# Will this change to a Trainium2 kernel pass its check?

The kernel runs 3 model parts in a row (gemma270, modernb, openelm) on the 8 cores of one Trainium2 chip. It is written with Tile and Bass and kept as a source tree under src/, which a build step joins into one file. The check builds it, runs it in the instruction-level simulator with the race detector on, and compares the outputs with a reference. The source before the change passes.

## The change

~~~diff
--- a/src/common/stream.py
+++ b/src/common/stream.py
@@ -1,8 +1,8 @@
 from src.common.arena import BF16
-RING, PIECE, WINDOW = 8, 2560, 6
+RING, PIECE, WINDOW = 10, 2560, 6
 class Load:
     def __init__(self, tensor, dst, src, span):
-        self.tensor, self.dst, self.src, self.span = tensor, dst, src, span
+        self.tensor, self.dst, self.src, self.span, self.sem = tensor, dst, src, span, None
         count, parts = dst.shape[1:3]
         size = (span.stop - span.start) // count
         step, cut = max(1, PIECE // size), -(-size // PIECE)
@@ -10,7 +10,7 @@
         self.pieces = [(slice(i, min(i + step, count)), part) for i in range(0, count, step) for part in cuts]
 class Stream:
     def __init__(self, k):
-        self.k, self.shelf, self.loads, self.sent, self.piece, self.live = k, k.arena.shelf["ring"], [], 0, 0, {}
+        self.k, self.shelf, self.loads, self.sent, self.turn, self.live = k, k.arena.shelf["ring"], [], 0, 0, {}
         self.sems = [k.tc.alloc_semaphore(f"stream{i}") for i in range(RING)]
     def plan(self, name, shape, src, rows=slice(None), view=None):
         size = 2
@@ -35,26 +35,29 @@
                 break
             self.sent += 1
         return out
-    def send(self, most=None, after=(), pieces=None):
+    def next(self):
+        self.turn += 1
+        return self.sems[self.turn % RING]
+    def send(self, most=None, after=(), pieces=None, window=WINDOW):
         nc, table, under_way = self.k.nc, {}, []
         todo = self.ready(most, pieces)
         if not todo:
             return
-        with self.k.tc.tile_critical(name=f"stream{self.piece}", done=table):
+        with self.k.tc.tile_critical(name=f"stream{self.turn}", done=table):
             if after:
                 nc.sync.clobber_nop([nc.sync.lower_ap(t[:]) for t in after])
+            last = {}
             for load, piece in todo:
-                if len(under_way) >= WINDOW:
-                    nc.sync.wait_ge(*under_way[-WINDOW])
-                sem = self.sems[self.piece % RING]
+                if len(under_way) >= window:
+                    nc.sync.wait_ge(*under_way[-window])
+                sem = load.sem = load.sem or self.next()
                 under_way.append((sem, 16 * sum(sem is other for other, _ in under_way) + 16))
                 nc.sync.dma_start(load.dst[:, *piece], load.src[:, *piece]).then_inc(sem, 16)
-                table[under_way[-1]] = [load.tensor[:]]
-                self.piece += 1
-            table[under_way[0]].extend(t[:] for t in after)
+                last[load] = under_way[-1]
+            table |= {point: [load.tensor[:]] for load, point in last.items()}
+            table[last[todo[0][0]]].extend(t[:] for t in after)
     def hold(self, *tensors):
-        sem, nc = self.sems[self.piece % RING], self.k.nc
-        self.piece += 1
+        sem, nc = self.next(), self.k.nc
         with self.k.tc.tile_critical(name="hold", done={(sem, 1): [t[:] for t in tensors]}):
             nc.sync.keepalive_nop([nc.sync.lower_ap(t[:]) for t in tensors]).then_inc(sem, 1)
     def end(self):
--- a/src/gemma/kv.py
+++ b/src/gemma/kv.py
@@ -5,35 +5,26 @@
 from src.gemma.config import CH, EPS, HALVES, KV
 ACT = mybir.ActivationFunctionType
 ALU = mybir.AluOpType
-def project(k, l, t, w):
+def make(k, l, t, w):
     nc, n, pl = k.nc, t.n, k.g
-    bk, bv = (k.arena.bank[i] for i in KV[t.g][:2])
-    with Section(k, f"g{l}_kv_{t.g.name}") as s:
-        pk, pv = wide(bk, [HALVES, n]), wide(bv, [256])[:n]
+    bk, bv, bs = (k.arena.bank[i] for i in KV[t.g])
+    pk, pv, total = wide(bk, [HALVES, n]), wide(bv, [256])[:n], wide(bs, [n])
+    with Section(k, "kv") as s:
         for e in range(HALVES):
             for ch in range(CH):
-                mm = nc.tensor.matmul(pk[:, e, :], w.k[:, ch, 128 * e : 128 * e + 128], t.h[:, ch, :], start=ch == 0, stop=ch == CH - 1)
-        s.wait(nc.scalar, s.pe(mm))
+                nc.tensor.matmul(pk[:, e, :], w.k[:, ch, 128 * e : 128 * e + 128], t.h[:, ch, :], start=ch == 0, stop=ch == CH - 1)
+        nc.scalar.activation(t.ksq[:], pk, ACT.Square)
         for ch in range(CH):
-            mm = nc.tensor.matmul(pv, t.h[:, ch, :], w.v[:, ch, :], start=ch == 0, stop=ch == CH - 1)
-        valued = s.pe(mm)
-        s.act(nc.scalar.activation(t.ksq[:], pk, ACT.Square))
+            if ch == 3:
+                summed = norms.sums(k, s, total, t.ksq)
+            nc.tensor.matmul(pv, t.h[:, ch, :], w.v[:, ch, :], start=ch == 0, stop=ch == CH - 1)
         for e in range(HALVES):
-            s.act(nc.scalar.activation(t.kg[:, e, :], pk[:, e, :], ACT.Copy, scale=pl.knorm.cols[:, e, l : l + 1]))
-        s.wait(nc.scalar, valued)
-        s.act(nc.scalar.activation(t.vs[:], pv, ACT.Copy))
-        s.ends(pe=[w.k, w.v, t.h, bk, bv], act=[bk, bv, t.ksq, t.kg, t.vs, pl.knorm.cols])
-def turn(k, l, t):
-    nc, n, c, bank = k.nc, t.n, k.c, k.arena.bank[KV[t.g][2]]
-    with Section(k, f"g{l}_kturn_{t.g.name}") as s:
-        total = wide(bank, [n])
-        rooted = norms.root(k, s, t.rk[:], total, c.eps(256, EPS), norms.sums(k, s, total, t.ksq))
-        s.dve(nc.vector.tensor_tensor(t.kt[:], t.kg[:], t.cos[:].unsqueeze(1).broadcast_to([128, HALVES, n]), ALU.mult))
+            nc.scalar.activation(t.kg[:, e, :], pk[:, e, :], ACT.Copy, scale=pl.knorm.cols[:, e, l : l + 1])
+        norms.root(k, s, t.rk[:], total, k.c.eps(256, EPS), summed)
+        nc.scalar.activation(t.vs[:], pv, ACT.Copy)
+        nc.vector.tensor_tensor(t.kt[:], t.kg[:], t.cos[:].unsqueeze(1).broadcast_to([128, HALVES, n]), ALU.mult)
         for e in range(HALVES):
-            turned = s.dve(nc.vector.tensor_tensor(t.ku[:, e, :], t.kg[:, 1 - e, :], t.sin[:, e, :], ALU.mult))
-        s.wait(nc.vector, turned)
-        turned = s.dve(nc.vector.tensor_tensor(t.kt[:], t.kt[:], t.ku[:], ALU.add))
-        s.wait(nc.vector, turned, rooted)
-        s.dve(nc.vector.tensor_tensor(t.ks[:], t.kt[:], t.rk[:].unsqueeze(1).broadcast_to([128, HALVES, n]), ALU.mult))
-        s.ends(pe=[t.ksq, c.ones, bank], act=[bank, t.rk, c.epsilon], dve=[t.kg, t.kt, t.ku, t.cos, t.sin, t.rk, t.ks])
+            nc.vector.tensor_tensor(t.ku[:, e, :], t.kg[:, 1 - e, :], t.sin[:, e, :], ALU.mult)
+        nc.vector.tensor_tensor(t.kt[:], t.kt[:], t.ku[:], ALU.add)
+        nc.vector.tensor_tensor(t.ks[:], t.kt[:], t.rk[:].unsqueeze(1).broadcast_to([128, HALVES, n]), ALU.mult)
 
--- a/src/gemma/order.py
+++ b/src/gemma/order.py
@@ -37,10 +37,9 @@
     a, b = (pl.tok[g] for g in GROUPS)
     if l == 0:
         with Flow(k, "g0_keys"):
-            kv.project(k, l, a, w)
             load.angles(k, a)
+            kv.make(k, l, a, w)
             load.enter(k, b)
-            kv.turn(k, l, a)
         send(k, l, a)
         load.mask(k)
     with Flow(k, f"g{l}_ask"):
@@ -48,10 +47,10 @@
         norm.root(k, b, ((ENTER[B][2], 0), DOWN[B][2])[l])
         norm.pre(k, b)
         query.project(k, l, a, w)
-        kv.project(k, l, b, w)
+        list(query.turn(k, a))
         if l == 0:
             load.angles(k, b)
-        kv.turn(k, l, b)
+        kv.make(k, l, b, w)
     send(k, l, b)
     k.stream.send(after=[b.ks, b.vs])
     if l == 1:
@@ -60,15 +59,14 @@
         query.project(k, l, b, w)
         attend(k, l, a, b, w)
         gated(k, l, a, b, w)
-    k.stream.free(w.k, w.v, w.q, w.o, *w.gate, *w.up)
-    k.stream.send((2, 4)[l])
+        down(k, l, a, b, w)
+    k.stream.free(w.k, w.v, w.q, w.o, *w.gate, *w.up, w.down)
     if l == 0:
+        k.stream.send(2, window=4)
         ahead.loads(k)
-    with Flow(k, f"g{l}_down"):
-        down(k, l, a, b, w)
-    k.stream.free(w.down)
-    if l == 0:
         send(k, 1, a)
+    else:
+        k.stream.send(4, window=4)
 def gated(k, l, a, b, w):
     nc, pl = k.nc, k.g
     norm.weigh(k, b, OUT[B][0], pl.norm[2 + l])
@@ -102,15 +100,16 @@
     else:
         hand.pick(k, a, 8, 32)
     proj.down(k, l, b, w, range(2, 5))
+    norm.weigh(k, b, DOWN[B][0], pl.norm[6 + l])
     if l == 0:
         norm.root(k, a, DOWN[A][2])
         norm.pre(k, a)
-    norm.weigh(k, b, DOWN[B][0], pl.norm[6 + l])
     norm.root(k, b, DOWN[B][1])
     if l == 0:
+        beat(k, 3, 2, 4)
         norm.post(k, b)
-        kv.project(k, 1, a, k.gw[1])
-        kv.turn(k, 1, a)
+        kv.make(k, 1, a, k.gw[1])
+        beat(k, 3, 4, 4)
     else:
         hand.pick_ahead(k, b, 40, 32)
         hand.hand(k, (5, 6))
@@ -127,13 +126,15 @@
     query.roots(k, l, a)
     score[0](), score[1]()
     query.roots(k, l, b)
-    score[4](A)
     top[0](), soft[0](), top[1](), soft[1]()
-    beat(k, 4, 4, 4)
+    asked = query.turn(k, b)
+    next(asked)
+    beat(k, 4, 5, 4)
     scale[0](), turn[0]()
-    beat(k, 4, 2, 4)
+    next(asked)
     scale[1](), turn[1]()
-    score[3](A), mix[0](), keep[0](), mix[1](), keep[1]()
+    next(asked)
+    score[4](A), mix[0](), keep[0](), score[3](A), mix[1](), keep[1]()
     score[4](B), score[3](B)
     top[4](), soft[4](), top[3](), soft[3]()
     if l:
--- a/src/gemma/query.py
+++ b/src/gemma/query.py
@@ -7,31 +7,26 @@
 ALU = mybir.AluOpType
 def project(k, l, t, w):
     nc, n, pl = k.nc, t.n, k.g
-    banks = [k.arena.bank[i] for i in QUERY[t.g]]
-    with Section(k, f"g{l}_query_{t.g.name}") as s:
-        for e in range(HALVES):
-            pq = wide(banks[e], [HEADS, n])
-            for h in range(HEADS):
-                at = 256 * h + 128 * e
-                for ch in range(CH):
-                    mm = nc.tensor.matmul(pq[:, h, :], w.q[:, ch, at : at + 128], t.h[:, ch, :], start=ch == 0, stop=ch == CH - 1)
-            asked = s.pe(mm)
-            s.wait(nc.scalar, asked)
-            gained = s.act(nc.scalar.activation(t.qg[:, e], pq, ACT.Copy, scale=pl.qnorm.cols[:, e, l : l + 1]))
-            s.act(nc.scalar.activation(t.qsq[:, e].rearrange("p b h a -> p h b a"), pq.rearrange("p h (b a) -> p h b a", a=32), ACT.Square))
-            s.wait(nc.vector, gained)
-            s.dve(nc.vector.tensor_tensor(t.qt[:, e], t.qg[:, e], t.cos[:].unsqueeze(1).broadcast_to([128, HEADS, n]), ALU.mult))
-        for e in range(HALVES):
-            turned = s.dve(nc.vector.tensor_tensor(t.qu[:, e], t.qg[:, 1 - e], t.sin[:, e, :].unsqueeze(1).broadcast_to([128, HEADS, n]), ALU.mult))
-        s.wait(nc.vector, turned)
-        for e in range(HALVES):
-            split = [a[:, e].rearrange("p h (b a) -> p h b a", a=32) for a in (t.qt, t.qu)]
-            s.dve(nc.vector.tensor_tensor(t.q[:, e].rearrange("p b h a -> p h b a"), *split, ALU.add))
-        s.ends(
-            pe=[w.q, t.h, *banks],
-            act=[*banks, t.qg, t.qsq, pl.qnorm.cols],
-            dve=[t.qg, t.cos, t.sin, t.qt, t.qu, t.q],
-        )
+    for e in range(HALVES):
+        pq = wide(k.arena.bank[QUERY[t.g][e]], [HEADS, n])
+        for h in range(HEADS):
+            at = 256 * h + 128 * e
+            for ch in range(CH):
+                nc.tensor.matmul(pq[:, h, :], w.q[:, ch, at : at + 128], t.h[:, ch, :], start=ch == 0, stop=ch == CH - 1)
+        nc.scalar.activation(t.qg[:, e], pq, ACT.Copy, scale=pl.qnorm.cols[:, e, l : l + 1])
+        nc.scalar.activation(t.qsq[:, e].rearrange("p b h a -> p h b a"), pq.rearrange("p h (b a) -> p h b a", a=32), ACT.Square)
+def turn(k, t):
+    nc, every = k.nc, [128, HEADS, t.n]
+    for e in range(HALVES):
+        nc.vector.tensor_tensor(t.qt[:, e], t.qg[:, e], t.cos[:].unsqueeze(1).broadcast_to(every), ALU.mult)
+    yield
+    for e in range(HALVES):
+        nc.vector.tensor_tensor(t.qu[:, e], t.qg[:, 1 - e], t.sin[:, e, :].unsqueeze(1).broadcast_to(every), ALU.mult)
+    yield
+    for e in range(HALVES):
+        split = [a[:, e].rearrange("p h (b a) -> p h b a", a=32) for a in (t.qt, t.qu)]
+        nc.vector.tensor_tensor(t.q[:, e].rearrange("p b h a -> p h b a"), *split, ALU.add)
+    yield
 def roots(k, l, t):
     nc, c, n, bank = k.nc, k.c, t.n, k.arena.bank[ROWS[t.g]]
     with Section(k, f"g{l}_roots_{t.g.name}") as s:
~~~

## Review

The change rewrites semaphore use in the weight stream, merges kv.project and kv.turn into kv.make, and takes the Section out of query.project, with query.turn split off. What does src/common/stream.py hold around send, hold, free and end, and how are ready loads chosen?

~~~text
$ cat -n src/common/stream.py | sed -n '1,80p'
1	from src.common.arena import BF16
2	RING, PIECE, WINDOW = 8, 2560, 6
3	class Load:
4	    def __init__(self, tensor, dst, src, span):
5	        self.tensor, self.dst, self.src, self.span = tensor, dst, src, span
6	        count, parts = dst.shape[1:3]
7	        size = (span.stop - span.start) // count
8	        step, cut = max(1, PIECE // size), -(-size // PIECE)
9	        cuts = [slice(parts * i // cut, parts * (i + 1) // cut) for i in range(cut)]
10	        self.pieces = [(slice(i, min(i + step, count)), part) for i in range(0, count, step) for part in cuts]
11	class Stream:
12	    def __init__(self, k):
13	        self.k, self.shelf, self.loads, self.sent, self.piece, self.live = k, k.arena.shelf["ring"], [], 0, 0, {}
14	        self.sems = [k.tc.alloc_semaphore(f"stream{i}") for i in range(RING)]
15	    def plan(self, name, shape, src, rows=slice(None), view=None):
16	        size = 2
17	        for n in shape[1:]:
18	            size *= n
19	        if self.shelf.at + size > self.shelf.end:
20	            self.shelf.reopen()
21	        first = self.shelf.at
22	        tensor = self.shelf.put(name, shape, BF16)
23	        self.loads.append(Load(tensor, view(tensor[:]) if view else tensor[rows], src, range(first, self.shelf.at)))
24	        return tensor
25	    def ready(self, most, pieces):
26	        out = []
27	        for load in self.loads[self.sent : self.sent + (most or len(self.loads))]:
28	            held = [other for name, other in self.live.items() if name != load.tensor.name]
29	            if any(load.span.start < other.stop and other.start < load.span.stop for other in held):
30	                break
31	            self.live[load.tensor.name] = load.span
32	            while load.pieces and len(out) != pieces:
33	                out.append((load, load.pieces.pop(0)))
34	            if load.pieces:
35	                break
36	            self.sent += 1
37	        return out
38	    def send(self, most=None, after=(), pieces=None):
39	        nc, table, under_way = self.k.nc, {}, []
40	        todo = self.ready(most, pieces)
41	        if not todo:
42	            return
43	        with self.k.tc.tile_critical(name=f"stream{self.piece}", done=table):
44	            if after:
45	                nc.sync.clobber_nop([nc.sync.lower_ap(t[:]) for t in after])
46	            for load, piece in todo:
47	                if len(under_way) >= WINDOW:
48	                    nc.sync.wait_ge(*under_way[-WINDOW])
49	                sem = self.sems[self.piece % RING]
50	                under_way.append((sem, 16 * sum(sem is other for other, _ in under_way) + 16))
51	                nc.sync.dma_start(load.dst[:, *piece], load.src[:, *piece]).then_inc(sem, 16)
52	                table[under_way[-1]] = [load.tensor[:]]
53	                self.piece += 1
54	            table[under_way[0]].extend(t[:] for t in after)
55	    def hold(self, *tensors):
56	        sem, nc = self.sems[self.piece % RING], self.k.nc
57	        self.piece += 1
58	        with self.k.tc.tile_critical(name="hold", done={(sem, 1): [t[:] for t in tensors]}):
59	            nc.sync.keepalive_nop([nc.sync.lower_ap(t[:]) for t in tensors]).then_inc(sem, 1)
60	    def end(self):
61	        assert self.sent == len(self.loads), f"not loaded: {[load.tensor.name for load in self.loads[self.sent :]]}"
62	    def free(self, *tensors):
63	        for tensor in tensors:
64	            del self.live[tensor.name]
65	def packed(matrix, rows=128):
66	    return matrix.rearrange("(p c) n -> p c n", p=rows)
67	def blocks(matrix, rows=128):
68	    return matrix.rearrange("(c p) n -> p c n", p=rows)
69	def groups(matrix, each, rows=128):
70	    return matrix.rearrange("(c p e) n -> p c e n", p=rows, e=each)
71	def grouped(each):
72	    return lambda t: t.rearrange("p (c e) n -> p c e n", e=each)
~~~

The stream chooses a new semaphore for each piece out of eight, so six pieces in flight never share one; the change gives all pieces of a load one semaphore. Which lines of src call send, hold, free or plan, and with what piece limits?

~~~text
$ grep -rnE 'stream\.(send|hold|free|end)|\bstream\b.*=|\.plan\(|plan\(' src
src/modernb/order.py:18:    k.stream.send(after=[k.m.hand])
src/modernb/order.py:45:    k.stream.free(w.k, w.q, w.v, w.o, w.gate, w.up, w.down)
src/modernb/order.py:46:    k.stream.send(5)
src/modernb/plan.py:43:        def plan(name, rows, cols, split=packed):
src/modernb/plan.py:44:            return k.stream.plan("m_w" + name, [P, rows // P, cols], split(k.ins["modernb_w_" + name][:, :]))
src/modernb/plan.py:45:        self.k, self.q, self.v = (plan(n, D, D) for n in "kqv")
src/modernb/plan.py:46:        self.o = plan("o", D, D, blocks)
src/modernb/plan.py:47:        self.gate, self.up = plan("gate", D, 1152), plan("up", D, 1152)
src/modernb/plan.py:48:        self.down = k.stream.plan("m_wdown", [P, HT, D], groups(k.ins["modernb_w_down"][:, :], EACH), view=grouped(EACH))
src/gemma/order.py:18:    k.stream.send(3)
src/gemma/order.py:56:    k.stream.send(after=[b.ks, b.vs])
src/gemma/order.py:63:    k.stream.free(w.k, w.v, w.q, w.o, *w.gate, *w.up)
src/gemma/order.py:64:    k.stream.send((2, 4)[l])
src/gemma/order.py:69:    k.stream.free(w.down)
src/gemma/plan.py:67:        def plan(name, rows, cols, each=None, first=0):
src/gemma/plan.py:71:            return k.stream.plan(name, shape, **split)
src/gemma/plan.py:72:        self.k, self.v, self.q = plan("k", D, 256), plan("v", D, 256), plan("q", D, 1024)
src/gemma/plan.py:73:        self.o = plan("o", 1024, D, HALVES)
src/gemma/plan.py:74:        halves = [[plan(name, D, 1024, first=first) for name in ("gate", "up")] for first in (0, 1024)]
src/gemma/plan.py:76:        self.down = plan("down", 2048, D, EACH)
src/common/stream.py:15:    def plan(self, name, shape, src, rows=slice(None), view=None):
src/common/stream.py:43:        with self.k.tc.tile_critical(name=f"stream{self.piece}", done=table):
src/openelm/order.py:12:    k.stream.free(k.kpast)
src/openelm/order.py:13:    k.stream.send(after=[k.m.rows])
src/openelm/order.py:28:    k.stream.hold(pl.every)
src/openelm/order.py:35:    k.stream.hold(pl.parts)
src/openelm/order.py:41:    k.stream.end()
src/openelm/plan.py:50:    return k.stream.plan("e_" + name, [P, PAIRS, KT * 64], src, rows=slice(first, first + ROWS))
src/openelm/plan.py:55:            return plan("e_w" + n, [P, CH, width], groups(ins["openelm_w_" + n][:, :], EACH), view=grouped(EACH))
src/openelm/plan.py:58:        self.o = plan("e_wo", [P, QT, D], blocks(ins["openelm_w_o"][:, :]))
src/openelm/plan.py:61:        self.down = plan("e_wdown", [P, HT - 1, D], blocks(down[: P * (HT - 1), :]))
src/openelm/plan.py:62:        self.down2 = plan("e_wdown2", [P, 1, D], blocks(down[HIDDEN - P :, :]))
src/kernel.py:13:        self.stream = Stream(self)
~~~

What do the pages on the chip and on Tile say about several transfers that increment one semaphore, and about races on semaphores?

~~~text
$ grep -rnE '[Ss]emaphore.*(race|order|DMA|dma|queue|reset|clear)|(race|DMA|dma|queue).*semaphore' docs
(library or docs, not printed)
~~~

The grep pointed to docs/trainium-docs/engines/05-dma-engines.md lines 147 to 152: transfers in flight that share a semaphore can meet an intermediate wait early. What exactly does the page say of a window wait on a shared semaphore?

~~~text
$ cat -n docs/trainium-docs/engines/05-dma-engines.md | sed -n '127,175p'
(library or docs, not printed)
~~~

The page at line 152 says plainly that intermediate waits on a semaphore shared by transfers in flight can pass early. Order of the gemma block decides how the loads, flows and turns interleave. What does src/gemma/order.py hold before the change?

~~~text
$ cat -n src/gemma/order.py | sed -n '1,80p'
1	from functools import partial
2	from src import ahead
3	from src.common import consts, gains
4	from src.common.flow import Flow
5	from src.common.pulse import beat
6	from src.gemma import attn, gate, kv, load, norm, proj, query
7	from src.gemma.config import A, B, DOWN, ENTER, GROUPS, OUT
8	from src.modernb import enter as hand
9	def start(k):
10	    nc, pl = k.nc, k.g
11	    pid = nc.scalar.partition_id()
12	    load.small(k, nc.sync, pl.norm)
13	    load.small(k, nc.sync, pl.knorm, pl.qnorm)
14	    nc.scalar.preload_act_table_set("natural_log_exp_and_others")
15	    for t in pl.tok.values():
16	        load.rows(k, t, nc.scalar, pid)
17	        load.turns(k, t, nc.scalar, pid)
18	    k.stream.send(3)
19	    k.pid = nc.sync.partition_id()
20	    load.key_places(k, nc.sync)
21	    load.row_places(k, nc.sync, k.pid)
22	def enter(k):
23	    pl, bank = k.g, k.arena.bank
24	    consts.build(k)
25	    with Flow(k, "g_enter"):
26	        beat(k, 6, 5, 4)
27	        for i, g in enumerate((pl.norm, pl.knorm, pl.qnorm)):
28	            gains.turn(k, g, bank[(2, 5, 7)[i]])
29	        load.enter(k, pl.tok[A])
30	        beat(k, 6, 2, 4)
31	        norm.gained(k, pl.tok[A], pl.norm[0])
32	        norm.root(k, pl.tok[A], (ENTER[A][2], 0))
33	        norm.pre(k, pl.tok[A])
34	        beat(k, 6, 2, 4)
35	def layer(k, l):
36	    pl, w = k.g, k.gw[l]
37	    a, b = (pl.tok[g] for g in GROUPS)
38	    if l == 0:
39	        with Flow(k, "g0_keys"):
40	            kv.project(k, l, a, w)
41	            load.angles(k, a)
42	            load.enter(k, b)
43	            kv.turn(k, l, a)
44	        send(k, l, a)
45	        load.mask(k)
46	    with Flow(k, f"g{l}_ask"):
47	        norm.gained(k, b, pl.norm[l])
48	        norm.root(k, b, ((ENTER[B][2], 0), DOWN[B][2])[l])
49	        norm.pre(k, b)
50	        query.project(k, l, a, w)
51	        kv.project(k, l, b, w)
52	        if l == 0:
53	            load.angles(k, b)
54	        kv.turn(k, l, b)
55	    send(k, l, b)
56	    k.stream.send(after=[b.ks, b.vs])
57	    if l == 1:
58	        ahead.masks(k)
59	    with Flow(k, f"g{l}_attend"):
60	        query.project(k, l, b, w)
61	        attend(k, l, a, b, w)
62	        gated(k, l, a, b, w)
63	    k.stream.free(w.k, w.v, w.q, w.o, *w.gate, *w.up)
64	    k.stream.send((2, 4)[l])
65	    if l == 0:
66	        ahead.loads(k)
67	    with Flow(k, f"g{l}_down"):
68	        down(k, l, a, b, w)
69	    k.stream.free(w.down)
70	    if l == 0:
71	        send(k, 1, a)
72	def gated(k, l, a, b, w):
73	    nc, pl = k.nc, k.g
74	    norm.weigh(k, b, OUT[B][0], pl.norm[2 + l])
75	    gate.multiply(k, a, w, 0, False)
76	    norm.root(k, b, OUT[B][1])
77	    norm.post(k, b)
78	    norm.gained(k, b, pl.norm[4 + l])
79	    gate.multiply(k, a, w, 0, True)
80	    gate.multiply(k, a, w, 1, False)
~~~

In the order file layer 0 projects keys with the layer 1 weights inside down, and the change sends two loads only after down. Which load comes in which place of the ring?

~~~text
$ cat -n src/gemma/plan.py | sed -n '1,80p'
1	from src.common.arena import BF16, F32, P
2	from src.common.gains import Gains
3	from src.common.stream import grouped, groups, packed
4	from src.gemma.config import CH, D, EACH, GROUPS, HALVES, HEADS, HT
5	class Tokens:
6	    def __init__(self, k, g):
7	        self.g, self.n = g, g.n
8	    def early(self, work):
9	        n, s = self.n, "_" + self.g.name
10	        self.cos = work("g_cos" + s, [P, n])
11	        self.sin = work("g_sin" + s, [P, 2, n])
12	        self.kg = work("g_kg" + s, [P, HALVES, n])
13	        self.ksq = work("g_ksq" + s, [P, HALVES, n])
14	        self.kt = work("g_kt" + s, [P, HALVES, n], F32)
15	        self.ku = work("g_ku" + s, [P, HALVES, n], F32)
16	        self.rk = work("g_rk" + s, [P, n], F32)
17	        self.ks = work("g_ks" + s, [P, HALVES, n])
18	        self.vs = work("g_vs" + s, [n, 256])
19	        self.q = work("g_q" + s, [P, HALVES, n // 32, HEADS, 32])
20	        self.rq = work("g_rq" + s, [P, n // 32], F32)
21	        self.nrq = work("g_nrq" + s, [P, n // 32], F32)
22	        self.mix = work("g_mix" + s, [P, HALVES, HEADS, n])
23	    def late(self, shelf):
24	        work, n, s = shelf.put, self.n, "_" + self.g.name
25	        self.sq = work("g_sq" + s, [P, CH, n])
26	        self.rs = work("g_rs" + s, [P, n], F32)
27	        self.y = work("g_y" + s, [P, CH, n], F32)
28	        self.h = work("g_h" + s, [P, CH, n])
29	        self.x = work("g_x" + s, [P, CH, n], F32)
30	        self.out = shelf.arena.shelf["side"].put("g_rows" + s, [n, D])
31	        back = shelf.at
32	        self.qg = work("g_qg" + s, [P, HALVES, HEADS, n])
33	        self.qsq = work("g_qsq" + s, [P, HALVES, n // 32, HEADS, 32])
34	        self.qt = work("g_qt" + s, [P, HALVES, HEADS, n])
35	        self.qu = work("g_qu" + s, [P, HALVES, HEADS, n])
36	        end, shelf.at = shelf.at, back
37	        self.gel = [work(f"g_gel{i}" + s, [P, HT // self.g.turns, n]) for i in range(2)]
38	        self.hid = work("g_hid" + s, [P, HT, n])
39	        assert shelf.at <= end
40	        shelf.at = end
41	class Plan:
42	    def __init__(self, k):
43	        work, wire, const = (k.arena.shelf[n].put for n in ("work", "wire", "const"))
44	        self.tok = {g: Tokens(k, g) for g in GROUPS}
45	        for i, t in enumerate(self.tok.values()):
46	            at = [k.arena.shelf["work"].at + 2560 * j for j in (i, 2 + i)]
47	            t.rows = k.arena.at(f"g_pairs_{t.g.name}", [t.n // 2, 2, D], BF16, at[0])
48	            t.turns = k.arena.at(f"g_turns_{t.g.name}", [t.n // 2, 2, 2, P], BF16, at[1])
49	        self.p = [work(f"g_p{i}", [P, 1280]) for i in range(2)]
50	        self.pt = [work(f"g_pt{i}", [P, 10, P]) for i in range(2)]
51	        self.stat = [work(f"g_stat{i}", [P, 16], F32) for i in range(2)]
52	        for t in self.tok.values():
53	            t.early(work)
54	        for t in self.tok.values():
55	            t.late(k.arena.shelf["work"])
56	        self.keys = [{g: wire(f"g_keys{l}_{g.name}", [P, 8, HALVES, g.n]) for g in GROUPS} for l in range(2)]
57	        self.vals = [{g: wire(f"g_vals{l}_{g.name}", [P, g.n // 16, 256]) for g in GROUPS} for l in range(2)]
58	        self.y0 = k.nc.dram_tensor("y0_all", [8, 160, D], BF16, addr_space="Shared")
59	        self.causal = const("g_causal", [P, 256])
60	        self.places = k.arena.shelf["side"].put("g_places", [P, 256], F32)
61	        self.place = k.arena.shelf["side"].put("g_place", [P, 1], F32)
62	        self.norm = Gains(k, "g_norm", ["gemma270_g_" + n for n in ("a", "a2", "m", "m2")], D, CH, 1.0, D**0.5)
63	        self.qnorm = Gains(k, "g_qnorm", ["gemma270_g_qn"], 256, 1, 0.0, 16.0 * 0.0625)
64	        self.knorm = Gains(k, "g_knorm", ["gemma270_g_kn"], 256, 1, 0.0, 16.0)
65	class Weights:
66	    def __init__(self, k, layer):
67	        def plan(name, rows, cols, each=None, first=0):
68	            src = k.ins["gemma270_w_" + name][layer, :, first : first + cols]
69	            name, shape = f"g{layer}_{name}{first or ''}", [P, rows // P, cols]
70	            split = dict(src=groups(src, each), view=grouped(each)) if each else dict(src=packed(src))
71	            return k.stream.plan(name, shape, **split)
72	        self.k, self.v, self.q = plan("k", D, 256), plan("v", D, 256), plan("q", D, 1024)
73	        self.o = plan("o", 1024, D, HALVES)
74	        halves = [[plan(name, D, 1024, first=first) for name in ("gate", "up")] for first in (0, 1024)]
75	        self.gate, self.up = zip(*halves)
76	        self.down = plan("down", 2048, D, EACH)
~~~

The ring shelf is opened in the arena. Which lines of src use put, reopen and the semaphore count?

~~~text
$ grep -rnE 'shelf|alloc_semaphore|reopen' src
src/modernb/plan.py:7:        k.arena.shelf["work"].reopen()
src/modernb/plan.py:8:        work, side, const, wire = (k.arena.shelf[n].put for n in ("work", "side", "const", "wire"))
src/gemma/plan.py:23:    def late(self, shelf):
src/gemma/plan.py:24:        work, n, s = shelf.put, self.n, "_" + self.g.name
src/gemma/plan.py:30:        self.out = shelf.arena.shelf["side"].put("g_rows" + s, [n, D])
src/gemma/plan.py:31:        back = shelf.at
src/gemma/plan.py:36:        end, shelf.at = shelf.at, back
src/gemma/plan.py:39:        assert shelf.at <= end
src/gemma/plan.py:40:        shelf.at = end
src/gemma/plan.py:43:        work, wire, const = (k.arena.shelf[n].put for n in ("work", "wire", "const"))
src/gemma/plan.py:46:            at = [k.arena.shelf["work"].at + 2560 * j for j in (i, 2 + i)]
src/gemma/plan.py:55:            t.late(k.arena.shelf["work"])
src/gemma/plan.py:60:        self.places = k.arena.shelf["side"].put("g_places", [P, 256], F32)
src/gemma/plan.py:61:        self.place = k.arena.shelf["side"].put("g_place", [P, 1], F32)
src/common/arena.py:20:    def reopen(self):
src/common/arena.py:28:        assert self.at <= self.end, f"shelf {self.name} is full at {name}: {self.at - self.end} bytes over"
src/common/arena.py:36:        self.shelf = {name: Shelf(self, name) for name in MAP}
src/common/gains.py:6:    def __init__(self, k, name, names, width, each, add, times, shelf="side"):
src/common/gains.py:10:        self.raw = k.arena.shelf[shelf].put(f"{name}_raw", [self.rows, width])
src/common/gains.py:11:        self.cols = k.arena.shelf["const"].put(f"{name}_cols", [P, self.chunks, self.rows], F32)
src/common/stream.py:13:        self.k, self.shelf, self.loads, self.sent, self.piece, self.live = k, k.arena.shelf["ring"], [], 0, 0, {}
src/common/stream.py:14:        self.sems = [k.tc.alloc_semaphore(f"stream{i}") for i in range(RING)]
src/common/stream.py:19:        if self.shelf.at + size > self.shelf.end:
src/common/stream.py:20:            self.shelf.reopen()
src/common/stream.py:21:        first = self.shelf.at
src/common/stream.py:22:        tensor = self.shelf.put(name, shape, BF16)
src/common/stream.py:23:        self.loads.append(Load(tensor, view(tensor[:]) if view else tensor[rows], src, range(first, self.shelf.at)))
src/common/order.py:5:        self.sets = [{lane: tc.alloc_semaphore(f"s{i}_{lane}") for lane in LANES} for i in range(SETS)]
src/common/order.py:17:        self.sems = {"load": self.k.tc.alloc_semaphore(self.name)} if self.alone else self.k.lanes.next()
src/common/consts.py:8:        put = k.arena.shelf["const"].put
src/common/matrices.py:6:        put = k.arena.shelf["const"].put
src/common/matrices.py:7:        self.raw = k.arena.shelf["side"].put("c_square", [P, 4 * P], F32)
src/openelm/plan.py:7:        wire, work, side, const = (k.arena.shelf[n].put for n in ("wire", "work", "side", "const"))
src/openelm/plan.py:17:        k.arena.shelf["cache"].reopen()
src/openelm/plan.py:18:        self.keys = k.arena.shelf["cache"].put("e_keys", [P, PAIRS, KT // 2, P])
src/openelm/plan.py:21:        k.arena.shelf["work"].reopen()
~~~

The grep showed the shelves are in src/common/arena.py. How large is the ring and which other shelves lie beside it?

~~~text
$ cat -n src/common/arena.py | sed -n '1,50p'
1	from math import prod
2	from concourse import mybir
3	F32, BF16 = mybir.dt.float32, mybir.dt.bfloat16
4	WIDTH = {F32: 4, BF16: 2}
5	P = 128
6	MAP = {
7	    "const": (0, 4 * 1024),
8	    "wire": (4 * 1024, 32 * 1024),
9	    "work": (36 * 1024, 44 * 1024),
10	    "side": (80 * 1024, 18 * 1024),
11	    "cache": (98 * 1024, 10 * 1024),
12	    "ring": (108 * 1024, 99 * 1024 + 512),
13	}
14	PSUM = (2, 3, 1, 1, 1)
15	class Shelf:
16	    def __init__(self, arena, name):
17	        self.arena, self.name = arena, name
18	        first, size = MAP[name]
19	        self.first, self.at, self.end = arena.base + first, arena.base + first, arena.base + first + size
20	    def reopen(self):
21	        self.at = self.first
22	    def put(self, name, shape, dtype=BF16):
23	        size = WIDTH[dtype]
24	        for n in shape[1:]:
25	            size *= n
26	        here = self.at
27	        self.at = here + (size + 31) // 32 * 32
28	        assert self.at <= self.end, f"shelf {self.name} is full at {name}: {self.at - self.end} bytes over"
29	        return self.arena.at(name, shape, dtype, here)
30	class Arena:
31	    def __init__(self, nc):
32	        self.nc = nc
33	        total = max(first + size for first, size in MAP.values())
34	        self.base = (nc.sbuf_base + 63) // 64 * 64
35	        nc.alloc_sbuf_tensor("slab", [P, self.base - nc.sbuf_base + total], mybir.dt.uint8)
36	        self.shelf = {name: Shelf(self, name) for name in MAP}
37	        self.bank = []
38	        self.where = {}
39	        for size in PSUM:
40	            tensor = nc.alloc_psum_tensor(f"psum{len(self.bank)}", [P, 512 * size], F32)
41	            self.where[tensor.name] = "psum", 2048 * len(self.bank), 2048 * size
42	            self.bank += [Bank(tensor, i) for i in range(size)]
43	    def at(self, name, shape, dtype, offset):
44	        tensor = self.nc.alloc_sbuf_tensor_at(name, list(shape), dtype, offset=offset)
45	        self.where[tensor.name] = "sbuf", offset, prod(shape[1:]) * WIDTH[dtype]
46	        return tensor
47	class Bank:
48	    def __init__(self, psum, i):
49	        self.psum, self.first = psum, 512 * i
50	    def __getitem__(self, _):
~~~

The ring holds 101888 bytes, and layer 1 weights k and v fall behind layer 0 down at 87040 to 92160. The grep showed the lane semaphores in src/common/order.py. The changed code opens a Section in kv.make without ends; what do Section and its exit do?

~~~text
$ cat -n src/common/order.py | sed -n '1,80p'
1	LANES = ("pe", "act", "dve", "pool", "load")
2	SETS = 2
3	class Lanes:
4	    def __init__(self, tc):
5	        self.sets = [{lane: tc.alloc_semaphore(f"s{i}_{lane}") for lane in LANES} for i in range(SETS)]
6	        self.turn = 0
7	    def next(self):
8	        self.turn += 1
9	        return self.sets[self.turn % SETS]
10	class Section:
11	    def __init__(self, k, name, alone=False):
12	        self.k, self.name, self.alone = k, name, alone
13	        self.count, self.seen, self.table = dict.fromkeys(LANES, 0), {}, {}
14	    def __enter__(self):
15	        if self.k.flow:
16	            return self
17	        self.sems = {"load": self.k.tc.alloc_semaphore(self.name)} if self.alone else self.k.lanes.next()
18	        self.guard = self.k.tc.tile_critical(name=self.name, done=self.table)
19	        self.guard.__enter__()
20	        return self
21	    def __exit__(self, *error):
22	        return None if self.k.flow else self.guard.__exit__(*error)
23	    def mark(self, lane, inst, by=1):
24	        if self.k.flow:
25	            assert lane != "load", "no loads in a flow"
26	            return lane, 0
27	        inst.then_inc(self.sems[lane], by)
28	        self.count[lane] += by
29	        return lane, self.count[lane]
30	    def pe(self, inst):
31	        return self.mark("pe", inst)
32	    def act(self, inst):
33	        return self.mark("act", inst)
34	    def dve(self, inst):
35	        return self.mark("dve", inst)
36	    def pool(self, inst):
37	        return self.mark("pool", inst)
38	    def load(self, inst):
39	        return self.mark("load", inst, 16)
40	    def wait(self, engine, *points):
41	        for lane, n in points:
42	            if self.seen.get((id(engine), lane), 0) < n:
43	                self.seen[id(engine), lane] = n
44	                engine.wait_ge(self.sems[lane], n)
45	    def done(self, point, *tensors):
46	        if self.k.flow:
47	            return
48	        lane, n = point
49	        listed = {t[:].tensor.name: t[:] for t in tensors}
50	        self.table.setdefault((self.sems[lane], n), []).extend(listed.values())
51	    def ends(self, **lanes):
52	        if self.k.flow:
53	            return
54	        for lane in LANES:
55	            if self.count[lane]:
56	                self.done((lane, self.count[lane]), *lanes.pop(lane, ()))
57	        assert not lanes, f"{self.name}: no marks on {list(lanes)}"
~~~

Section and its marks on pe, act, dve and pool do nothing inside a Flow. Flow and its scheduling decide how the new plain instructions are ordered. What does src/common/flow.py do at entry and exit?

~~~text
$ cat -n src/common/flow.py | sed -n '1,60p'
1	import numpy as np
2	from src.common.arena import WIDTH
3	QUEUES = {"tensor": "pe", "scalar": "act", "vector": "dve", "gpsimd": "pool"}
4	LANES = list(QUEUES.values())
5	class Op:
6	    def __init__(self, lane, at, engine, method, args, kwargs):
7	        self.lane, self.at, self.engine, self.method, self.args, self.kwargs = lane, at, engine, method, args, kwargs
8	        self.waits, self.marked, self.value, self.tensors, self.known = [], False, 0, {}, None
9	class Queue:
10	    def __init__(self, flow, lane, engine):
11	        self.flow, self.lane, self.engine = flow, lane, engine
12	    def __getattr__(self, method):
13	        return lambda *args, **kwargs: self.flow.add(self.lane, self.engine, method, args, kwargs)
14	class Recorder:
15	    def __init__(self, flow, nc):
16	        self.nc = nc
17	        for queue, lane in QUEUES.items():
18	            setattr(self, queue, Queue(flow, lane, getattr(nc, queue)))
19	    def __getattr__(self, name):
20	        return getattr(self.nc, name)
21	class Memory:
22	    def __init__(self):
23	        self.writer = {}
24	        self.reader = {}
25	        self.bank = {}
26	    def words(self, table, key):
27	        if key not in table:
28	            table[key] = np.full((4, 512), -1, np.int32)
29	        return table[key]
30	class Flow:
31	    def __init__(self, k, name):
32	        self.k, self.name = k, name
33	        self.ops, self.order, self.memory = [], {lane: [] for lane in LANES}, Memory()
34	        self.known = {lane: dict.fromkeys(LANES, -1) for lane in LANES}
35	    def __enter__(self):
36	        assert not self.k.flow, "a flow is open"
37	        self.nc, self.k.flow = Recorder(self, self.k.nc), self
38	        return self
39	    def __exit__(self, *error):
40	        self.k.flow = None
41	        if not error[0]:
42	            self.issue()
43	    def place(self, ap):
44	        where = self.k.arena.where.get(ap.tensor.name)
45	        assert where, f"{ap.tensor.name} has no place in the arena"
46	        space, base, size = where
47	        width = WIDTH[ap.dtype]
48	        row = size // width
49	        (step, count), *dims = ap.ap
50	        first, at = divmod(ap.offset, row)
51	        last = first + (step // row) * (count - 1) if count > 1 else first
52	        groups = list(range(first // 32, last // 32 + 1))
53	        at = np.array([at])
54	        for step, count in dims:
55	            at = np.unique((at[:, None] + step * np.arange(count if step else 1)[None, :]).ravel())
56	        words = (base + at * width) // 2
57	        if space == "psum":
58	            return groups, sorted({int(w) // 1024 for w in words})
59	        if width == 4:
60	            words = np.concatenate([words, words + 1])
~~~

The Flow was read to line 60 and the rest makes the waits and lanes. How are waits and done values formed, and do reads of a PSUM bank hold back a later matmul?

~~~text
$ cat -n src/common/flow.py | sed -n '61,140p'
61	        return groups, {int(b): words[words // 512 == b] % 512 for b in np.unique(words // 512)}
62	    def add(self, lane, engine, method, args, kwargs):
63	        op = Op(lane, len(self.order[lane]), engine, method, args, kwargs)
64	        number, memory = len(self.ops), self.memory
65	        self.ops.append(op)
66	        self.order[lane].append(op)
67	        named = [(i == 0, a) for i, a in enumerate(args)] + [(n in ("out", "accum_out"), a) for n, a in kwargs.items()]
68	        operands = [(out, a) for out, a in named if hasattr(a, "tensor") and hasattr(a, "ap")]
69	        needs, placed = {}, []
70	        for out, a in operands:
71	            op.tensors[a.tensor.name] = a.tensor
72	            groups, words = self.place(a)
73	            placed.append((out, groups, words))
74	            if isinstance(words, list):
75	                for other in LANES:
76	                    if other != lane:
77	                        last = max(memory.bank.get((b, g, other), -1) for b in words for g in groups)
78	                        needs[other] = max(needs.get(other, -1), last)
79	                continue
80	            for block, w in words.items():
81	                found = set(np.unique(memory.words(memory.writer, block)[np.ix_(groups, w)]).tolist()) - {-1}
82	                for other in (self.ops[n] for n in found):
83	                    if other.lane != lane or (not out and lane != "pe"):
84	                        needs[other.lane] = max(needs.get(other.lane, -1), other.at)
85	                if out:
86	                    for other in LANES:
87	                        if other != lane and (block, other) in memory.reader:
88	                            last = int(memory.reader[block, other][np.ix_(groups, w)].max())
89	                            needs[other] = max(needs.get(other, -1), last)
90	        self.wait(op, {other: at for other, at in needs.items() if at > self.known[lane][other]})
91	        for out, groups, words in placed:
92	            if isinstance(words, list):
93	                memory.bank.update({(b, g, lane): op.at for b in words for g in groups})
94	                continue
95	            for block, w in words.items():
96	                table = memory.words(memory.writer, block) if out else memory.words(memory.reader, (block, lane))
97	                table[np.ix_(groups, w)] = number if out else op.at
98	        return op
99	    def wait(self, op, needs):
100	        known = self.known[op.lane]
101	        wanted = {other: self.order[other][at] for other, at in needs.items()}
102	        for other, last in wanted.items():
103	            if not any(o != other and w.known[other] >= last.at for o, w in wanted.items()):
104	                last.marked = True
105	                op.waits.append(last)
106	        for last in wanted.values():
107	            for lane in LANES:
108	                known[lane] = max(known[lane], last.known[lane])
109	        op.known = dict(known) | {op.lane: op.at}
110	    def issue(self):
111	        sems, table, last = self.k.lanes.next(), {}, {}
112	        for op in self.ops:
113	            last.update({(op.lane, name): op for name in op.tensors})
114	        for op in last.values():
115	            op.marked = True
116	        for lane in LANES:
117	            for i, op in enumerate(op for op in self.order[lane] if op.marked):
118	                op.value = i + 1
119	        with self.k.tc.tile_critical(name=self.name, done=table):
120	            for op in self.ops:
121	                for other in op.waits:
122	                    op.engine.wait_ge(sems[other.lane], other.value)
123	                inst = getattr(op.engine, op.method)(*op.args, **op.kwargs)
124	                if op.marked:
125	                    inst.then_inc(sems[op.lane], 1)
126	            for (lane, name), op in last.items():
127	                table.setdefault((sems[lane], op.value), []).append(op.tensors[name][:])
~~~

The Flow adds waits between engines, in traced order, where their operands meet in words or PSUM banks, so moved key parts stay ordered. Does the check stop at the shared window waits?

## Verdict

1. Before, stream.py took a new semaphore per piece (RING 8, WINDOW 6), so a window wait met one transfer's increments. Now all pieces of a load share load.sem, while wait_ge(*under_way[-window]) still names intermediate counts.
2. gate is [128, 5, 1024]: 2048 bytes per chunk, PIECE 2560, so 5 pieces. In the send after b.ks and b.vs, the second piece of up waits for the first of gate at 16 while later gate pieces, on the same semaphore, are in flight. 05-dma-engines.md line 152: such increments can meet that wait early. This weighs most and likely fires. The detector's rule was not seen, so its reaction is open.
3. Ring: layer 0 takes 87040 bytes, k and v of layer 1 end at 92160 of 101888, q wraps. Both are sent before attend, so the later send(2) starves nothing in down. This point is closed.
4. query.project lost its Section and kv.make keeps one without marks or waits of its own; Section is inert inside a Flow, and flow.py lines 62 to 109 add waits by traced order. This point is closed.

Forecast: semaphore race.

## The check

~~~text
tile_stack_gemma270_modernb_openelm.py: 43 modules, 1936 lines
E   concourse.bass_interp.WorkerRaceCondition: Worker process crashed during simulation: 1 (exit code 1), 3 (exit code 1), 4 (exit code 1), 6 (exit code 1), 7 (exit code 1), 8 (exit code 1)
E   Worker 1 raised bass_rust.SemaphoreRace: SP (I-703) waits for semaphore $115 stream4 >= 16, which can be met by SP (I-696) (incremented it to 16) and also by SP (I-699) (incremented it to 64): on hardware the wait may pass after either.
E   (The other workers' errors are in this exception's `raised`, and on stderr.)
1 failed
~~~

## Finding the cause

The check answered the open question: it raised a SemaphoreRace on stream4 at a wait for 16 that I-696 and I-699 can meet. Do the log's lines place the three instructions in src/common/stream.py, and do all workers name a stream wait?

~~~text
$ grep -rnE 'SemaphoreRace|stream\.py|I-696|I-699|I-703' check.log
29:bass_rust.SemaphoreRace: SP (I-703) waits for semaphore $115 stream4 >= 16, which can be met by SP (I-696) (incremented it to 16) and also by SP (I-699) (incremented it to 64): on hardware the wait may pass after either.
43:bass_rust.SemaphoreRace: SP (I-703) waits for semaphore $115 stream4 >= 16, which can be met by SP (I-696) (incremented it to 16) and also by SP (I-699) (incremented it to 64): on hardware the wait may pass after either.
57:bass_rust.SemaphoreRace: SP (I-703) waits for semaphore $115 stream4 >= 16, which can be met by SP (I-696) (incremented it to 16) and also by SP (I-699) (incremented it to 64): on hardware the wait may pass after either.
71:bass_rust.SemaphoreRace: SP (I-703) waits for semaphore $115 stream4 >= 16, which can be met by SP (I-696) (incremented it to 16) and also by SP (I-699) (incremented it to 64): on hardware the wait may pass after either.
85:bass_rust.SemaphoreRace: SP (I-703) waits for semaphore $115 stream4 >= 16, which can be met by SP (I-696) (incremented it to 16) and also by SP (I-699) (incremented it to 64): on hardware the wait may pass after either.
99:bass_rust.SemaphoreRace: SP (I-703) waits for semaphore $115 stream4 >= 16, which can be met by SP (I-696) (incremented it to 16) and also by SP (I-699) (incremented it to 64): on hardware the wait may pass after either.
114:E   Worker 1 raised bass_rust.SemaphoreRace: SP (I-703) waits for semaphore $115 stream4 >= 16, which can be met by SP (I-696) (incremented it to 16) and also by SP (I-699) (incremented it to 64): on hardware the wait may pass after either.
~~~

The race lies at a shared count of stream4. How does the changed stream file order the window wait, the semaphore choice and the record of the last point?

~~~text
$ grep -rnE 'under_way|last|load\.sem|WINDOW|window|next\(' src/common/stream.py
2:RING, PIECE, WINDOW = 10, 2560, 6
38:    def next(self):
41:    def send(self, most=None, after=(), pieces=None, window=WINDOW):
42:        nc, table, under_way = self.k.nc, {}, []
49:            last = {}
51:                if len(under_way) >= window:
52:                    nc.sync.wait_ge(*under_way[-window])
53:                sem = load.sem = load.sem or self.next()
54:                under_way.append((sem, 16 * sum(sem is other for other, _ in under_way) + 16))
56:                last[load] = under_way[-1]
57:            table |= {point: [load.tensor[:]] for load, point in last.items()}
58:            table[last[todo[0][0]]].extend(t[:] for t in after)
60:        sem, nc = self.next(), self.k.nc
~~~

The log names the same wait, I-703 on stream4 for 16, in all its SemaphoreRace lines; it gave no source lines. The changed file waits at line 52 on the piece that stands window places back, while line 53 gives the pieces of a load one semaphore. Does the check pass when only final points are waited for?

The check names SP's wait I-703 on stream4 for 16, which I-696 (to 16) and I-699 (to 64) can both meet. In src/common/stream.py line 53 now gives all pieces of a load one semaphore. The four counts 16 to 64 fit the first load of the send after b.ks and b.vs, o of layer 0, cut into four pieces. Line 52 still waits on under_way[-window] whatever piece that is: with window 6, the seventh piece waits for the first piece of o at 16 while its other three may be in flight. By 05-dma-engines.md each transfer runs on up to 16 engines that finish independently, so increments of several transfers can together meet 16. Line 53 set it off; before, each piece in the window had its own semaphore. A load's total is met only when all its pieces have landed.

~~~diff
--- a/src/common/stream.py
+++ b/src/common/stream.py
@@ -48,7 +48,7 @@
                 nc.sync.clobber_nop([nc.sync.lower_ap(t[:]) for t in after])
             last = {}
             for load, piece in todo:
-                if len(under_way) >= window:
+                if len(under_way) >= window and under_way[-window] in last.values():
                     nc.sync.wait_ge(*under_way[-window])
                 sem = load.sem = load.sem or self.next()
                 under_way.append((sem, 16 * sum(sem is other for other, _ in under_way) + 16))
~~~

The build likely succeeds and the race on stream4 should be gone, because each remaining window wait names the total of a finished load. The kernel likely passes on all 8 cores. The looser throttle, with some more transfers in flight, is the main remaining doubt.

~~~text
tile_stack_gemma270_modernb_openelm.py: 43 modules, 1936 lines
Relative error of output 0 in the simulator: 5.701e-03
Relative error of output 1 in the simulator: 6.490e-03
Relative error of output 2 in the simulator: 6.877e-03
1 passed
~~~

## Why

In src/common/stream.py the change gives all pieces of one load the semaphore load.sem, while the window wait still names the count of whichever piece stands window places back. The check raised a SemaphoreRace: SP's wait I-703 for stream4 at 16 could be met by I-696, which brought it to 16, and by I-699, which brought it to 64. That these are pieces of g0_o is inferred from piece counts; the messages name no tile. With the wait kept only where its point is in last.values(), and nothing else altered, the check passed.

In these runs, window waits held where each piece in the window had its own semaphore or the wait named a load's last count, and failed at a first piece's count on a semaphore its later pieces also raised.

Read before the verdict: src/common/stream.py:1-80, docs/trainium-docs/engines/05-dma-engines.md:127-175, src/gemma/order.py:1-80, src/gemma/plan.py:1-80, src/common/arena.py:1-50, src/common/order.py:1-80, src/common/flow.py:1-60, src/common/flow.py:61-140.
